# Will this change to a Trainium2 kernel pass its check?

The kernel runs 3 model parts in a row (beit, qwen317, starcoder3) on the 8 cores of one Trainium2 chip. It is written with Tile and Bass and kept as a source tree under src/, which a build step joins into one file. The check builds it, runs it in the instruction-level simulator with the race detector on, and compares the outputs with a reference. The source before the change passes.

## The change

~~~diff
--- a/src/beit/ln1.py
+++ b/src/beit/ln1.py
@@ -1,6 +1,6 @@
 from src.beit import fold, load
 from src.beit.config import FT, TILES
-from src.common import clock, stream
+from src.common import clock, consts, stream
 from src.common.counts import ROOT_LN1, STAT_LN1
 from src.common.kit import ACT, ADD, MUL, SUB
 SEMS = ("l_z", "l_st", "l_hn", "l_tr", "l_ev", "l_qk", "l_v", "l_qe", "l_ve")
@@ -45,6 +45,8 @@
         if i < TILES:
             nc.wait_ge(s["stat"], STAT_LN1 + i + 1)
             nc.activation(k.sb("b_rs")[:, i : i + 1], k.sb("b_mv")[:, i, 1:2], ACT.Sqrt, bias=k.sb("eps6")[:]).then_inc(s["root"], 1)
+        if i == 0:
+            consts.loads(k, nc, 1, 3)
         if i != 1 and i <= TILES:
             n = max(i - 1, 0)
             nc.wait_ge(s["l_tr"], n + 1)
--- a/src/beit/load.py
+++ b/src/beit/load.py
@@ -2,7 +2,7 @@
 from src.beit.config import ORDER, SLOT, TILES
 from src.common.consts import VECS, column
 from src.common.kit import ADD, MUL
-WQKV, BV, TOEP, WO, WUP, FILL, SMALL, WDOWN, END = 2, 8, 9, 10, 12, 13, 18, 25, 26
+WQKV, BV, TOEP, WO, WUP, SMALL, FILL, WDOWN, END = 2, 8, 9, 10, 12, 13, 20, 25, 26
 X = (0, 1, 5, 6, 7)
 SEMS = ("b_pre", "b_ga")
 MIXED = (("a_in", 80),)
@@ -16,18 +16,19 @@
     out.append((k.sb("b_toep")[:], bass.AP(bias[:, :].tensor, 0, [[1, 128], [1279, 2], [1, 1152]]), None))
     wo = rows(k, "beit_w_o")
     out += [(k.sb("b_wo")[:, j : j + 4, :], wo[:, j : j + 4, :], None) for j in (0, 4)]
-    out.append((k.sb("b_wup")[:], rows(k, "beit_w_up"), None))
-    assert len(out) == FILL
+    assert len(out) == WUP
     return out
 def loads(k, pid):
     x = k.ins["beit_x"]
-    out = [(k.sb(name)[:], k.ins[src][:].partition_broadcast(80), None) for name, src in (("b_bo", "beit_b_o"), ("b_lsa", "beit_ls_a"))]
+    out = [(k.sb("b_wup")[:], rows(k, "beit_w_up"), None)]
+    out += [(k.sb(name)[:], k.ins[src][:].partition_broadcast(80), None) for name, src in (("b_bo", "beit_b_o"), ("b_lsa", "beit_ls_a"))]
     for i in ORDER:
         a = SLOT[i]
         out.append((k.sb("b_xown")[a * 16 : (a + 1) * 16, :], x[bass.ds(pid * 16 + i * 128, 16), :], None))
-    out.append((k.sb("b_wdown")[:], rows(k, "beit_w_down"), MIXED))
-    assert len(out) == END - SMALL
+    assert len(out) == FILL - WUP
     return out
+def down_load(k):
+    return [(k.sb("b_wdown")[:], rows(k, "beit_w_down"), (("l_qe", 3 * TILES), ("l_ve", TILES)))]
 def by_eight(w):
     return w.rearrange("(p j) c -> p j c", j=8)
 def gains(k, engine):
--- a/src/beit/mlp.py
+++ b/src/beit/mlp.py
@@ -2,7 +2,7 @@
 from src.beit.config import EARLY, FT, GROUPS, MT, TILES
 from src.beit.oproj import RESIDUAL
 from src.common import clock, exchange, stream
-from src.common.consts import column
+from src.common.consts import VECS, column
 from src.common.kit import ACT
 SEMS = ("u_m", "u_g", "d_o", "d_ed", "d_ea", "d_sent")
 REMOTE = ("d_in0", "d_in1", "d_in2")
@@ -12,6 +12,7 @@
     if g == 0:
         clock.spin(k, 3, 10)
         stream.landed(k, nc, load.WUP)
+        nc.wait_ge(s["c_d"], VECS[2])
     nc.wait_ge(s[f"h_in{g}"], exchange.LANDED)
     for m in range(MT):
         if g:
--- a/src/beit/plan.py
+++ b/src/beit/plan.py
@@ -7,7 +7,7 @@
     folded, _ = stack(W1 + 35_328, ("b_wf", (128, 3, 8, 128), BF), ("b_bvb", (128, 128), F32), ("b_vrow", (1, 128), F32), ("b_one", (1, 128), F32),
                       ("b_kb", (128, 1), F32))
     weights2, _ = stack(ACTS + 40_960, ("b_p", (128, 3, 640), BF))
-    packs, _ = stack(ACTS + 55_296, ("vec_rows0", (128, 128), BF), ("vec_rows1", (128, 128), BF), ("vec_rows2", (128, 128), BF))
+    packs, _ = stack(ACTS + 55_296, ("vec_rows0", (128, 128), BF), ("vec_rows1", (128, 128), BF))
     first, _ = stack(ACTS, ("b_x", (128, 5, 1024), BF), ("b_hT", (128, 8, 640), BF))
     attn, end = stack(ACTS + 20_480, ("b_qT", (128, 2, 640), BF), ("b_kT", (128, 640), BF), ("b_v", (128, 5, 128), BF),
                       ("b_pT", (128, 2, 640), BF), ("b_mix", (128, 5, 128), BF), ("b_gb", (128, 2, 8), BF), ("b_g32", (128, 8), F32))
--- a/src/common/consts.py
+++ b/src/common/consts.py
@@ -7,7 +7,7 @@
 )
 WIDTH = tuple(sum(n for _, n in pack) for pack in PACKS)
 SEMS = ("c_pool", "c_d", "c_v0", "c_v1", "c_v2", "c_p")
-VECS = (7, 8, 9)
+VECS = (7, 8, 12)
 PLACE = ((3, 600), (2, 0), (2, 64))
 MASKED = -1e30
 def rows():
@@ -22,11 +22,12 @@
                 return k.sb(f"vecs{p}")[:, at + j : at + j + n]
             at += count
     raise KeyError(name)
-def loads(k, engine, p):
+def loads(k, engine, p, first=0, last=None):
     at = 0
-    for name, n in PACKS[p]:
+    for m, (name, n) in enumerate(PACKS[p]):
         src = k.ins[name][:].rearrange("(j f) -> j f", f=128)
-        engine.dma_start(out=k.sb(f"vec_rows{p}")[at : at + n, :], in_=src).then_inc(k.sem[f"c_v{p}"], 16)
+        if first <= m and (last is None or m < last):
+            engine.dma_start(out=k.sb(f"vec_rows{p}")[at : at + n, :], in_=src).then_inc(k.sem[f"c_v{p}"], 16)
         at += n
 def pool(k):
     nc, s = k.nc.gpsimd, k.sem["c_pool"]
@@ -44,7 +45,7 @@
 def turned(k, p):
     return k.bank_bf(PLACE[p][0])[:, PLACE[p][1] : PLACE[p][1] + WIDTH[p]]
 def vecs_dve(k, p):
-    k.nc.vector.wait_ge(k.sem["c_p"], 3 if p else 1)
+    k.nc.vector.wait_ge(k.sem["c_p"], p + 1)
     k.nc.vector.tensor_copy(k.sb(f"vecs{p}")[:], turned(k, p)).then_inc(k.sem["c_d"], 1)
 def dve_late(k):
     nc, s, ident = k.nc.vector, k.sem, k.sb("ident")
@@ -52,7 +53,7 @@
     nc.tensor_copy(k.sb("ident32")[:], ident[:]).then_inc(s["c_d"], 1)
     with k.nc.allow_low_precision("sums of zeros and one 1 are exact"):
         nc.tensor_reduce(k.sb("pick")[:], ident[:].rearrange("p (r q) -> p q r", q=16), axis=FREE, op=ADD).then_inc(s["c_d"], 1)
-    nc.wait_ge(s["c_d"], 11)
+    nc.wait_ge(s["c_d"], 10)
     nc.tensor_copy(k.sb("spread")[:, 112:128], k.sb("pick")[:]).then_inc(s["c_d"], 1)
 def pe(k, p):
     nc, s, n = k.nc.tensor, k.sem, WIDTH[p]
--- a/src/qwen/load.py
+++ b/src/qwen/load.py
@@ -1,25 +1,25 @@
-from src.beit.load import END as BEIT_END, FILL, MIXED, SMALL, rows
+from src.beit.load import END as BEIT_END, FILL, MIXED, WDOWN as BEIT_WDOWN, rows
 from src.common.kit import MUL
 WQ = FILL
 WKV = WQ + 1
-WO = BEIT_END + 2
-WDOWN = WO + 3
+WO = BEIT_END + 1
+WDOWN = WO + 4
 END = WDOWN + 6
-GATE_UP = (WKV + 2, WKV + 3, BEIT_END, BEIT_END + 1, WO + 1, WO + 2)
+GATE_UP = (WKV + 2, WKV + 3, BEIT_END, WO + 1, WO + 2, WO + 3)
 SEMS = ("q_small_in", "q_gain")
 def gate_up(k, c, n, credits):
     return k.sb("q_wgu")[:, c, :, n * 256 : (n + 1) * 256], rows(k, f"qwen317_w_{('gate', 'up')[n]}")[:, :, c * 256 : (c + 1) * 256], credits
 def first_loads(k):
     out = [(k.sb("q_wqkv")[:, :, lo : lo + n], rows(k, f"qwen317_w_{name}"), None) for name, lo, n in (("q", 0, 256), ("k", 256, 128), ("v", 384, 128))]
     out += [gate_up(k, 0, 0, None), gate_up(k, 0, 1, None)]
-    assert len(out) == SMALL - FILL
+    assert len(out) == BEIT_WDOWN - FILL
     return out
 def loads(k):
     normed, handed, joined = (("h_in1", 16),), (("y_in1", 16), ("ss_in1", 16)), (("h2_in0", 16),)
-    out = [gate_up(k, 1, 0, MIXED), gate_up(k, 1, 1, MIXED), (k.sb("q_wo")[:], rows(k, "qwen317_w_o"), normed),
+    out = [gate_up(k, 1, 0, MIXED), (k.sb("q_wo")[:], rows(k, "qwen317_w_o"), normed), gate_up(k, 1, 1, handed),
            gate_up(k, 2, 0, handed), gate_up(k, 2, 1, handed)]
     down = rows(k, "qwen317_w_down")
-    out += [(k.sb("q_wdown")[:, m, :], down[:, m, :], handed if m < 3 else joined) for m in range(6)]
+    out += [(k.sb("q_wdown")[:, m, :], down[:, m, :], handed if m < 2 else joined) for m in range(6)]
     assert len(out) == END - BEIT_END
     return out
 def small_sp(k):
@@ -30,10 +30,10 @@
         k.nc.sync.dma_start(out=k.sb("q_gnrow")[0:1, n * 128 : (n + 1) * 128], in_=k.ins[f"qwen317_g_{name}"][:].unsqueeze(0)).then_inc(s, 16)
 def gains_pe(k):
     k.nc.tensor.wait_ge(k.sem["q_small_in"], 64)
-    k.nc.tensor.matmul(k.bank(6)[:, 0:256], k.sb("ones")[0:1, :], k.sb("q_gnrow")[0:1, :], start=True, stop=True).then_inc(k.sem["q_gain"], 1)
+    k.nc.tensor.matmul(k.bank(2)[:, 256:512], k.sb("ones")[0:1, :], k.sb("q_gnrow")[0:1, :], start=True, stop=True).then_inc(k.sem["q_gain"], 1)
 def gains_dve(k):
     k.nc.vector.wait_ge(k.sem["q_gain"], 1)
-    k.nc.vector.tensor_copy(k.sb("q_gn")[:].rearrange("p n c -> p (n c)"), k.bank(6)[:, 0:256]).then_inc(k.sem["q_gain"], 1)
+    k.nc.vector.tensor_copy(k.sb("q_gn")[:].rearrange("p n c -> p (n c)"), k.bank(2)[:, 256:512]).then_inc(k.sem["q_gain"], 1)
 def tables_pool(k):
     nc, cs, gn, tab = k.nc.gpsimd, k.sb("q_cs"), k.sb("q_gn"), k.sb("q_tab")
     nc.wait_ge(k.sem["o_d"], 13)
--- a/src/qwen/plan.py
+++ b/src/qwen/plan.py
@@ -13,7 +13,7 @@
     attn2, _ = stack(W1, ("q_opart", (128, 2, 2048), BF))
     attn3, end = stack(ACTS + 45_568, ("b_hg", (128, 2, 256), BF), ("q_mixT", (128, 2, 2, 128), BF))
     attn4, end = stack(ACTS + 49_152, ("q_tab", (128, 2, 4, 3, 64), F32))
-    gains, _ = stack(ACTS + 56_064, ("q_gnrow", (1, 256), BF))
+    rows, _ = stack(W2 + 73_728, ("vec_rows2", (128, 128), BF), ("q_gnrow", (1, 256), BF))
     wide = [row for name in ("q_h_all", "q_h2_all") for row in stack(ACTS, (f"{name}0", (128, 8, 256), BF))[0] + stack(ACTS + 33_792, (f"{name}1", (128, 8, 256), BF))[0]]
     recv, _ = stack(ACTS + 4_096, ("q_recv_o", (128, 2, 2048), BF))
     recv2, _ = stack(W2, ("q_recv", (128, 2, 2048), BF))
@@ -24,5 +24,5 @@
                       *mlp.ROWS, ("r_sq", (128, 2, 256), F32), ("r_g", (128, 2, 384), F32), ("r_tok", (128, 2, 64), F32), ("r_rs", (128, 2, 16), F32),
                       ("s_mom", (128, 2, 48), F32), ("s_h", (128, 2, 384), BF))
     assert end <= ACTS + 58_880, end - ACTS
-    return weights + early + attn + attn2 + attn3 + attn4 + gains + recv + recv2 + wide + inputs + tok + part + acts
+    return weights + early + attn + attn2 + attn3 + attn4 + rows + recv + recv2 + wide + inputs + tok + part + acts
 
--- a/src/sections/first.py
+++ b/src/sections/first.py
@@ -18,9 +18,9 @@
     b_ln1.pe(k)
     b_attn.pe(k)
     consts.pe(k, 1)
+    b_oproj.pe(k)
     consts.pe(k, 2)
     q_load.gains_pe(k)
-    b_oproj.pe(k)
     b_mlp.up_pe(k, 0)
     b_mlp.down_pe(k, 0)
     b_mlp.down_pe(k, 1)
@@ -54,6 +54,7 @@
 def act(k):
     b_load.gains(k, k.nc.scalar)
     consts.loads(k, k.nc.scalar, 0)
+    consts.loads(k, k.nc.scalar, 1, 0, 3)
     b_ln1.act(k)
     b_attn.act(k)
     b_oproj.act(k)
@@ -88,11 +89,11 @@
     b_ln1.dve(k)
     b_attn.dve(k)
     consts.vecs_dve(k, 1)
-    consts.vecs_dve(k, 2)
     consts.dve_late(k)
     b_load.small_dve(k)
+    b_oproj.dve(k)
     q_load.gains_dve(k)
-    b_oproj.dve(k)
+    consts.vecs_dve(k, 2)
     b_mlp.down_dve(k, 0)
     b_mlp.down_dve(k, 1)
     for a in (0, 1):
@@ -125,8 +126,8 @@
 def pool(k):
     consts.pool(k)
     b_fold.scale_pool(k)
+    b_oproj.residual_pool(k)
     b_attn.pool(k)
-    b_oproj.residual_pool(k)
     b_oproj.pool(k)
     q_load.tables_pool(k)
     b_mlp.down_pool(k, 0)
@@ -145,10 +146,10 @@
     q_oproj.empty_pool(k, 1)
 def sp(k):
     stream.issue(k, b_load.first_loads(k), 0)
+    stream.issue(k, b_load.loads(k, k.nc.sync.partition_id()), b_load.WUP)
     stream.issue(k, q_load.first_loads(k), b_load.FILL)
-    consts.loads(k, k.nc.sync, 1)
+    stream.issue(k, b_load.down_load(k), b_load.WDOWN)
+    q_load.small_sp(k)
     consts.loads(k, k.nc.sync, 2)
-    q_load.small_sp(k)
-    stream.issue(k, b_load.loads(k, k.nc.sync.partition_id()), b_load.SMALL)
     stream.issue(k, q_load.loads(k), b_load.END, b_load.END)
 
~~~

## Review

The diff moves vec_rows2 out of the packs stack in src/beit/plan.py and changes wait counts in src/common/consts.py. Which increments of c_d, c_p and c_v exist, and in what order do the PE and DVE functions of consts.py use the rows and banks?

~~~text
$ cat -n src/common/consts.py | sed -n '1,75p'
1	from concourse import mybir
2	from src.common.kit import ADD, BF, F32, FREE
3	PACKS = (
4	    (("beit_b_q", 1), ("beit_b_k", 1)),
5	    (("beit_g_m", 8), ("beit_b_m", 8), ("beit_b_up", 4), ("beit_b_down", 8), ("beit_ls_m", 8)),
6	    (("qwen317_g_a", 16), ("qwen317_g_m", 16), ("starcoder3_g_m", 24), ("starcoder3_b_m", 24), ("starcoder3_b_up", 6)),
7	)
8	WIDTH = tuple(sum(n for _, n in pack) for pack in PACKS)
9	SEMS = ("c_pool", "c_d", "c_v0", "c_v1", "c_v2", "c_p")
10	VECS = (7, 8, 9)
11	PLACE = ((3, 600), (2, 0), (2, 64))
12	MASKED = -1e30
13	def rows():
14	    return [("ident", (128, 128), BF), ("flip", (128, 128), BF), ("pick", (128, 16), BF), ("spread", (128, 240), BF), ("ident32", (128, 128), F32), ("ones", (128, 128), BF),
15	            *((f"vecs{p}", (128, w), F32) for p, w in enumerate(WIDTH)),
16	            ("mask", (128, 128), BF), ("warm", (128, 8), F32), ("ones32", (128, 1), F32), ("twos32", (128, 1), F32), ("eps6", (128, 1), F32), ("eps5", (128, 1), F32)]
17	def column(k, name, j, n=1):
18	    for p, pack in enumerate(PACKS):
19	        at = 0
20	        for other, count in pack:
21	            if other == name:
22	                return k.sb(f"vecs{p}")[:, at + j : at + j + n]
23	            at += count
24	    raise KeyError(name)
25	def loads(k, engine, p):
26	    at = 0
27	    for name, n in PACKS[p]:
28	        src = k.ins[name][:].rearrange("(j f) -> j f", f=128)
29	        engine.dma_start(out=k.sb(f"vec_rows{p}")[at : at + n, :], in_=src).then_inc(k.sem[f"c_v{p}"], 16)
30	        at += n
31	def pool(k):
32	    nc, s = k.nc.gpsimd, k.sem["c_pool"]
33	    for name in ("ident", "flip", "mask"):
34	        nc.memset(k.sb(name)[:], 0.0).then_inc(s, 1)
35	    differ, least = mybir.AluOpType.not_equal, mybir.AluOpType.is_ge
36	    for n, (name, step, base, op, fill) in enumerate((("ident", -1, 0, differ, 1.0), ("flip", 1, -127, differ, 1.0), ("mask", -1, 0, least, MASKED))):
37	        t = k.sb(name)[:]
38	        nc.wait_ge(s, n + 1)
39	        nc.affine_select(out=t, in_=t, pattern=[[step, 128]], compare_op=op, fill=fill, base=base, channel_multiplier=1).then_inc(s, 1)
40	def dve(k):
41	    nc, s = k.nc.vector, k.sem
42	    for name, value in (("eps6", 1e-6), ("eps5", 1e-5), ("ones", 1.0), ("ones32", 1.0), ("twos32", 2.0), ("spread", 0.0)):
43	        nc.memset(k.sb(name)[:], value).then_inc(s["c_d"], 1)
44	def turned(k, p):
45	    return k.bank_bf(PLACE[p][0])[:, PLACE[p][1] : PLACE[p][1] + WIDTH[p]]
46	def vecs_dve(k, p):
47	    k.nc.vector.wait_ge(k.sem["c_p"], 3 if p else 1)
48	    k.nc.vector.tensor_copy(k.sb(f"vecs{p}")[:], turned(k, p)).then_inc(k.sem["c_d"], 1)
49	def dve_late(k):
50	    nc, s, ident = k.nc.vector, k.sem, k.sb("ident")
51	    nc.wait_ge(s["c_pool"], 4)
52	    nc.tensor_copy(k.sb("ident32")[:], ident[:]).then_inc(s["c_d"], 1)
53	    with k.nc.allow_low_precision("sums of zeros and one 1 are exact"):
54	        nc.tensor_reduce(k.sb("pick")[:], ident[:].rearrange("p (r q) -> p q r", q=16), axis=FREE, op=ADD).then_inc(s["c_d"], 1)
55	    nc.wait_ge(s["c_d"], 11)
56	    nc.tensor_copy(k.sb("spread")[:, 112:128], k.sb("pick")[:]).then_inc(s["c_d"], 1)
57	def pe(k, p):
58	    nc, s, n = k.nc.tensor, k.sem, WIDTH[p]
59	    nc.wait_ge(s["c_pool"], 4)
60	    nc.wait_ge(s[f"c_v{p}"], 16 * len(PACKS[p]))
61	    nc.transpose(turned(k, p), k.sb(f"vec_rows{p}")[0:n, :], k.sb("ident")[0:n, 0:n]).then_inc(s["c_p"], 1)
~~~

consts.py gives the old c_d order as six memsets, three vecs copies, ident32, pick, spread; c_v1 needs 80 over five DMAs; turned for packs 1 and 2 shares bank 2. Which lines across src/ wait on c_d, c_p or VECS, or touch bank 2?

~~~text
$ grep -rnE 'c_d"|c_p"|VECS|q_gain|small_sp|q_small_in|bank(_bf)?\(2\)|"spread"|"pick"|"ident32"' src
src/qwen/attn.py:12:        t = nc.transpose(k.bank_bf(2)[:, h * 128 : (h + 1) * 128], k.sb("q_qk")[:, a, h, :], k.sb("ident")[:])
src/qwen/attn.py:49:    nc.tensor_copy(k.sb("q_qkT")[:, a, :, :], k.bank_bf(2)[:, 0:384].rearrange("p (h t) -> p h t", h=3)).then_inc(s["q_td"], 1)
src/qwen/load.py:9:SEMS = ("q_small_in", "q_gain")
src/qwen/load.py:25:def small_sp(k):
src/qwen/load.py:26:    s = k.sem["q_small_in"]
src/qwen/load.py:32:    k.nc.tensor.wait_ge(k.sem["q_small_in"], 64)
src/qwen/load.py:33:    k.nc.tensor.matmul(k.bank(6)[:, 0:256], k.sb("ones")[0:1, :], k.sb("q_gnrow")[0:1, :], start=True, stop=True).then_inc(k.sem["q_gain"], 1)
src/qwen/load.py:35:    k.nc.vector.wait_ge(k.sem["q_gain"], 1)
src/qwen/load.py:36:    k.nc.vector.tensor_copy(k.sb("q_gn")[:].rearrange("p n c -> p (n c)"), k.bank(6)[:, 0:256]).then_inc(k.sem["q_gain"], 1)
src/qwen/load.py:40:    nc.wait_ge(k.sem["q_gain"], 2)
src/sections/third.py:5:USED = ("spread", "ident", "ones", "m_hid", "m_tok", "s_hx1", "s_bup", "s_wup", "s_wdown", "s_part", "s_recv", "s_res", *FIRST_USED)
src/sections/first.py:151:    q_load.small_sp(k)
src/sections/fourth.py:4:USED = ("spread", "s_recv", "s_res", "s_y2", *FIRST_USED)
src/common/rows.py:3:        mm = k.nc.tensor.matmul(ps[:, n * 16 : (n + 1) * 16], recv[:, n * 128 : (n + 1) * 128], k.sb("pick")[:], start=True, stop=True)
src/common/consts.py:9:SEMS = ("c_pool", "c_d", "c_v0", "c_v1", "c_v2", "c_p")
src/common/consts.py:10:VECS = (7, 8, 9)
src/common/consts.py:14:    return [("ident", (128, 128), BF), ("flip", (128, 128), BF), ("pick", (128, 16), BF), ("spread", (128, 240), BF), ("ident32", (128, 128), F32), ("ones", (128, 128), BF),
src/common/consts.py:42:    for name, value in (("eps6", 1e-6), ("eps5", 1e-5), ("ones", 1.0), ("ones32", 1.0), ("twos32", 2.0), ("spread", 0.0)):
src/common/consts.py:43:        nc.memset(k.sb(name)[:], value).then_inc(s["c_d"], 1)
src/common/consts.py:47:    k.nc.vector.wait_ge(k.sem["c_p"], 3 if p else 1)
src/common/consts.py:48:    k.nc.vector.tensor_copy(k.sb(f"vecs{p}")[:], turned(k, p)).then_inc(k.sem["c_d"], 1)
src/common/consts.py:52:    nc.tensor_copy(k.sb("ident32")[:], ident[:]).then_inc(s["c_d"], 1)
src/common/consts.py:54:        nc.tensor_reduce(k.sb("pick")[:], ident[:].rearrange("p (r q) -> p q r", q=16), axis=FREE, op=ADD).then_inc(s["c_d"], 1)
src/common/consts.py:55:    nc.wait_ge(s["c_d"], 11)
src/common/consts.py:56:    nc.tensor_copy(k.sb("spread")[:, 112:128], k.sb("pick")[:]).then_inc(s["c_d"], 1)
src/common/consts.py:61:    nc.transpose(turned(k, p), k.sb(f"vec_rows{p}")[0:n, :], k.sb("ident")[0:n, 0:n]).then_inc(s["c_p"], 1)
src/beit/fold.py:4:from src.common.consts import VECS, column
src/beit/fold.py:38:    nc.matmul(k.bank(2)[:, 0:128], k.sb("b_one")[0:1, :], k.sb("b_vrow")[0:1, :], start=True, stop=True).then_inc(s["w_b"], 1)
src/beit/fold.py:48:    nc.wait_ge(s["c_d"], VECS[0])
src/beit/fold.py:56:    nc.tensor_tensor(k.sb("b_bvb")[:], k.bank(2)[:, 0:128], k.sb("b_bv")[:], ADD).then_inc(s["w_d"], 1)
src/beit/load.py:3:from src.common.consts import VECS, column
src/beit/load.py:40:    nc.wait_ge(k.sem["c_d"], VECS[1])
src/beit/oproj.py:28:        t = nc.transpose(k.bank(6 + j // HALF)[:, j % HALF * OWN : (j % HALF + 1) * OWN], k.sb("b_x1")[:, j * 128 : (j + 1) * 128], k.sb("ident32")[0:OWN, 0:OWN])
src/star/mlp.py:46:        sel = k.sb("spread")[:, 112 - 16 * j : 240 - 16 * j]
~~~

The diff reorders calls in src/sections/first.py. What is the order of calls on PE there, and where do its moved calls stand?

~~~text
$ cat -n src/sections/first.py | sed -n '1,80p'
1	from src.beit import attn as b_attn
2	from src.beit import fold as b_fold
3	from src.beit import ln1 as b_ln1
4	from src.beit import load as b_load
5	from src.beit import mlp as b_mlp
6	from src.beit import oproj as b_oproj
7	from src.beit import tail as b_tail
8	from src.common import clock, consts, stream
9	from src.qwen import attn as q_attn
10	from src.qwen import load as q_load
11	from src.qwen import oproj as q_oproj
12	from src.qwen import qkv as q_qkv
13	def pe(k):
14	    k.nc.tensor.wait_ge(k.sem["c_pool"], 4)
15	    clock.spin(k, 3, 6)
16	    consts.pe(k, 0)
17	    clock.spin(k, 2, 3)
18	    b_ln1.pe(k)
19	    b_attn.pe(k)
20	    consts.pe(k, 1)
21	    consts.pe(k, 2)
22	    q_load.gains_pe(k)
23	    b_oproj.pe(k)
24	    b_mlp.up_pe(k, 0)
25	    b_mlp.down_pe(k, 0)
26	    b_mlp.down_pe(k, 1)
27	    b_mlp.up_pe(k, 1, lambda m: m % 2 and b_tail.reduce_pe(k, m // 2))
28	    b_tail.square_pe(k, 0)
29	    b_tail.square_pe(k, 1)
30	    b_mlp.down_pe(k, 2)
31	    q_qkv.pe(k, 0, 0, 16)
32	    q_qkv.pe(k, 1, 0, 8)
33	    q_attn.turn_pe(k, 0)
34	    q_qkv.pe(k, 1, 8, 12)
35	    q_attn.scores_pe(k, 0)
36	    q_qkv.pe(k, 1, 12, 16)
37	    b_mlp.down_pe(k, 3)
38	    q_attn.weights_pe(k, 0)
39	    q_attn.mix_pe(k, 0)
40	    q_oproj.pe(k, 0, 0, 2)
41	    q_attn.turn_pe(k, 1)
42	    q_oproj.pe(k, 0, 2, 4)
43	    q_attn.scores_pe(k, 1)
44	    b_mlp.down_pe(k, 4)
45	    q_attn.weights_pe(k, 1)
46	    q_attn.mix_pe(k, 1)
47	    q_oproj.sum_pe(k, 0)
48	    q_oproj.pe(k, 1, 0, 2)
49	    q_oproj.square_pe(k, 0)
50	    q_oproj.pe(k, 1, 2, 4)
51	    b_tail.late_pe(k)
52	    for a in range(5):
53	        b_tail.rows_pe(k, a)
54	def act(k):
55	    b_load.gains(k, k.nc.scalar)
56	    consts.loads(k, k.nc.scalar, 0)
57	    b_ln1.act(k)
58	    b_attn.act(k)
59	    b_oproj.act(k)
60	    b_mlp.up_act(k, 0)
61	    b_mlp.down_act(k, 0)
62	    b_mlp.down_act(k, 1)
63	    b_mlp.up_act(k, 1, 0, 2)
64	    b_tail.square_act(k, 0)
65	    b_mlp.up_act(k, 1, 2, 4)
66	    b_tail.square_act(k, 1)
67	    b_tail.square_out(k, 0)
68	    b_tail.square_out(k, 1)
69	    k.warm("Sqrt", 5)
70	    b_mlp.down_act(k, 2)
71	    q_qkv.root_act(k, 0)
72	    q_qkv.root_act(k, 1)
73	    q_qkv.empty_act(k, 0)
74	    q_attn.soft_act(k, 0)
75	    b_mlp.down_act(k, 3)
76	    q_qkv.empty_act(k, 1)
77	    q_oproj.empty_act(k, 0)
78	    q_attn.soft_act(k, 1)
79	    b_mlp.down_act(k, 4)
80	    k.warm("Sqrt", 2)
~~~

The grep shows c_d waits in fold.py line 48, beit/load.py line 40 and consts.py line 55, and src/sections/first.py calls b_oproj.pe after the packs on PE. One hazard is bank 2 under oproj. Which banks and waits does oproj use?

~~~text
$ cat -n src/beit/oproj.py | sed -n '1,80p'
1	from src.beit import load
2	from src.beit.config import FT, GROUPS, OWN, TILES
3	from src.common import clock, exchange, stream
4	from src.common.consts import column
5	from src.common.counts import ROOT_LN2, STAT_LN2
6	from src.common.kit import ACT, ADD, MUL, SUB
7	SEMS = ("o_p", "o_d", "o_a", "o_xb", "h_sent")
8	RESIDUAL = 19
9	QUARTERS, QUARTER = 4, 256
10	REMOTE = ("h_in0", "h_in1")
11	HALF = FT // 2
12	def pe(k):
13	    nc, s, ident, mixo, h2 = k.nc.tensor, k.sem, k.sb("ident"), k.sb("b_mixo"), k.sb("b_h2")
14	    clock.spin(k, 5, 10)
15	    nc.wait_ge(s["a_in"], exchange.LANDED * TILES)
16	    turn(nc, (k.bank_bf(0), k.bank_bf(1)), mixo, ident, s["o_p"])
17	    nc.wait_ge(s["o_d"], 1)
18	    nc.wait_ge(s["o_a"], 1)
19	    for n in range(QUARTERS):
20	        for j in range(FT):
21	            if n == 0 and j % HALF == 0:
22	                stream.landed(k, nc, load.WO + j // HALF)
23	            mm = nc.matmul(quarter(k, n), k.sb("b_mixT")[:, j, :], k.sb("b_wo")[:, j, n * QUARTER : (n + 1) * QUARTER], start=j == 0, stop=j == FT - 1)
24	        mm.then_inc(s["o_p"], 1)
25	    turn(nc, (k.bank_bf(4), k.bank_bf(5)), h2, ident, s["o_p"], ((s["o_d"], 15), (s["o_a"], 2)))
26	    nc.wait_ge(s["o_d"], 12)
27	    for j in range(FT):
28	        t = nc.transpose(k.bank(6 + j // HALF)[:, j % HALF * OWN : (j % HALF + 1) * OWN], k.sb("b_x1")[:, j * 128 : (j + 1) * 128], k.sb("ident32")[0:OWN, 0:OWN])
29	        if j % HALF == HALF - 1:
30	            t.then_inc(s["o_p"], 1)
31	def quarter(k, n):
32	    return k.bank(n)[0:OWN, 0:QUARTER]
33	def residual_pool(k):
34	    nc, s, xb = k.nc.gpsimd, k.sem["o_xb"], k.sb("b_xb")
35	    nc.wait_ge(k.sem["l_ve"], TILES)
36	    for n in range(7):
37	        stream.landed(k, nc, load.SMALL + n)
38	    nc.tensor_tensor(xb[:], k.sb("b_bo")[:], k.sb("b_lsa")[:], MUL).then_inc(s, 1)
39	    nc.wait_ge(s, 1)
40	    nc.tensor_tensor(xb[:], xb[:], k.sb("b_xown")[:], ADD).then_inc(s, 1)
41	def turn(nc, banks, src, ident, done, ready=None):
42	    for j in range(FT):
43	        if ready and j % HALF == 0:
44	            nc.wait_ge(*ready[j // HALF])
45	        t = nc.transpose(banks[j // HALF][:, j % HALF * OWN : (j % HALF + 1) * OWN], src[:, j * 128 : (j + 1) * 128], ident[0:OWN, 0:OWN])
46	        if j % HALF == HALF - 1:
47	            t.then_inc(done, 1)
48	def dve(k):
49	    nc, s, x1, xb = k.nc.vector, k.sem, k.sb("b_x1"), k.sb("b_xb")
50	    bn, mv, rs = k.sb("b_bn")[0:OWN], k.sb("b_mv")[0:OWN], k.sb("b_rs")[0:OWN]
51	    nc.wait_ge(s["o_p"], 1)
52	    nc.tensor_copy(k.sb("b_mixT")[:, 0:HALF, :], k.bank_bf(0)[:, 0 : HALF * OWN].rearrange("p (j t) -> p j t", t=OWN)).then_inc(s["o_d"], 1)
53	    nc.wait_ge(s["o_xb"], 2)
54	    for n in range(QUARTERS):
55	        at = slice(n * QUARTER, (n + 1) * QUARTER)
56	        nc.wait_ge(s["o_p"], 3 + n)
57	        nc.tensor_tensor(x1[:, at], quarter(k, n), k.sb("b_lsa")[:, at], MUL).then_inc(s["o_d"], 1)
58	        nc.wait_ge(s["o_d"], 3 * n + 2)
59	        nc.tensor_tensor(x1[:, at], x1[:, at], xb[:, at], ADD).then_inc(s["o_d"], 1)
60	        nc.wait_ge(s["o_d"], 3 * n + 3)
61	        nc.bn_stats(out=bn[:, n // 2, n % 2, :], in_=x1[:, at]).then_inc(s["o_d"], 1)
62	    nc.wait_ge(s["o_d"], 13)
63	    nc.bn_aggr(out=mv[:, 0, :], in_=bn[:, 0:2, :, :].rearrange("p a b c -> p (a b) c")).then_inc(s["stat"], 1)
64	    nc.wait_ge(s["root"], ROOT_LN2 + 1)
65	    nc.reciprocal(rs[:, 0:1], rs[:, 0:1]).then_inc(s["flip"], 1)
66	    nc.wait_ge(s["flip"], ROOT_LN2 + 1)
67	    nc.scalar_tensor_tensor(rs[:, 1:2], mv[:, 0, 0:1], -1.0, rs[:, 0:1], MUL, MUL).then_inc(s["o_d"], 1)
68	    nc.tensor_scalar(k.sb("b_h2")[:, 0:512], x1[:, 0:512], mv[:, 0, 0:1], rs[:, 0:1], SUB, MUL).then_inc(s["o_d"], 1)
69	    nc.wait_ge(s["o_p"], 8)
70	    turned = k.bank_bf(4, 2).rearrange("p (h x) -> p h x", h=2)[:, :, 0 : HALF * OWN].rearrange("p h (j t) -> p h j t", t=OWN)
71	    for g, (lo, hi) in enumerate(GROUPS):
72	        n = 16 * (hi - lo)
73	        tmp, out = (k.sb(f"b_h2{name}{g}")[:].rearrange("p (h j) t -> p h j t", h=2) for name in ("s", "T"))
74	        gain, bias = (column(k, f"beit_{name}_m", 0, FT).rearrange("p (h j) -> p h j", h=2).unsqueeze(3).to_broadcast([128, 2, HALF, n]) for name in ("g", "b"))
75	        nc.tensor_tensor(tmp, turned[:, :, :, 16 * lo : 16 * hi], gain, MUL).then_inc(s["o_d"], 1)
76	        nc.wait_ge(s["o_d"], 16 + 2 * g)
77	        nc.tensor_tensor(out, tmp, bias, ADD).then_inc(s["o_d"], 1)
78	    for h in range(2):
79	        nc.wait_ge(s["o_p"], 9 + h)
80	        src = k.bank(6 + h)[:, 0 : HALF * OWN].rearrange("p (j a q) -> p a j q", j=HALF, q=16)
~~~

Lines 19 to 32 put quarter 2 on bank 2 behind o_d at 1, lines 52 to 61 bring o_d to 12 only after the reader of quarter 2, and vecs_dve(1) stands ahead on DVE. The placement hazard: which tiles share bytes with b_x, b_xb and b_wdown?

~~~text
$ cat -n src/beit/plan.py | sed -n '1,45p'
1	from src.common.arena import stack
2	from src.common.kit import BF, F32
3	from src.common.layout import ACTS, TAIL, W1
4	def plan():
5	    weights, _ = stack(W1, ("b_toep", (128, 2, 1152), BF), ("b_wqkv", (128, 3, 8, 128), BF), ("b_wo", (128, 8, 1024), BF),
6	                       ("b_wup", (128, 8, 512), BF), ("b_wdown", (128, 4, 1024), BF))
7	    folded, _ = stack(W1 + 35_328, ("b_wf", (128, 3, 8, 128), BF), ("b_bvb", (128, 128), F32), ("b_vrow", (1, 128), F32), ("b_one", (1, 128), F32),
8	                      ("b_kb", (128, 1), F32))
9	    weights2, _ = stack(ACTS + 40_960, ("b_p", (128, 3, 640), BF))
10	    packs, _ = stack(ACTS + 55_296, ("vec_rows0", (128, 128), BF), ("vec_rows1", (128, 128), BF), ("vec_rows2", (128, 128), BF))
11	    first, _ = stack(ACTS, ("b_x", (128, 5, 1024), BF), ("b_hT", (128, 8, 640), BF))
12	    attn, end = stack(ACTS + 20_480, ("b_qT", (128, 2, 640), BF), ("b_kT", (128, 640), BF), ("b_v", (128, 5, 128), BF),
13	                      ("b_pT", (128, 2, 640), BF), ("b_mix", (128, 5, 128), BF), ("b_gb", (128, 2, 8), BF), ("b_g32", (128, 8), F32))
14	    assert end <= ACTS + 30_720
15	    ring, _ = stack(ACTS + 30_720, ("b_h", (128, 5, 1024), BF))
16	    mlp, end = stack(ACTS, ("b_h2T_all0", (128, 8, 8, 32), BF), ("b_h2T_all1", (128, 8, 8, 48), BF), ("b_recv", (128, 5, 1024), BF), ("b_part", (128, 5, 1024), BF),
17	                     ("b_hidT1", (128, 4, 384), BF), ("b_hidT0", (128, 4, 256), BF), ("b_h2", (80, 1024), BF), ("b_h2T0", (128, 8, 32), BF), ("b_h2T1", (128, 8, 48), BF),
18	                     ("b_ylate", (128, 3, 8, 16), F32))
19	    assert end <= ACTS + 40_960
20	    scaled = stack(ACTS + 55_296, ("b_h2s0", (128, 8, 32), F32))[0] + stack(ACTS + 56_832, ("b_h2s1", (128, 8, 48), F32))[0]
21	    keep, end = stack(ACTS + 40_960, ("b_x1", (80, 1024), F32), ("b_xb", (80, 1024), F32), ("b_bo", (80, 1024), BF),
22	                      ("b_lsa", (80, 1024), BF), ("b_mixo", (80, 1024), BF), ("b_mixT", (128, 8, 80), BF), ("b_bv", (128, 128), BF),
23	                      ("b_xown", (80, 1024), BF), ("b_bn", (128, 5, 2, 6), F32), ("b_mv", (128, 5, 2), F32), ("b_rs", (128, 5), F32),
24	                      ("b_nmax", (128, 10), F32), ("b_sum", (128, 10), F32), ("b_rec", (128, 10), F32), ("b_q8", (128, 1), F32),
25	                      ("b_bdl", (128, 8), F32), ("b_lsmT", (128, 8), F32), ("b_xbT", (128, 5, 8, 16), F32), ("b_y0T", (128, 5, 128), BF),
26	                      ("b_ytmp", (128, 2, 8, 16), F32), ("b_ysq", (128, 2, 128), BF), ("b_y0", (128, 5, 128), BF))
27	    assert end <= TAIL, end - ACTS
28	    return weights + weights2 + packs + folded + first + attn + ring + mlp + scaled + keep
~~~

The diff also edits the plan for qwen, where vec_rows2 and q_gnrow go to W2 + 73,728. Which qwen tiles are placed at W2 or near ACTS + 55,296, and how far do they reach?

~~~text
$ cat -n src/qwen/plan.py | sed -n '1,40p'
1	from src.common import mlp
2	from src.common.arena import stack
3	from src.common.kit import BF, F32
4	from src.common.layout import ACTS, TAIL, W1, W2
5	def plan():
6	    weights, end = stack(W2, ("q_wqkv", (128, 16, 512), BF), ("q_wo", (128, 2, 2048), BF), ("q_wgu", (128, 3, 16, 512), BF), ("q_wdown", (128, 6, 2048), BF))
7	    assert end == ACTS
8	    early, end = stack(TAIL, ("q_ss", (16, 2), F32), ("q_ss_all", (128, 2), F32), ("q_cs", (128, 2, 2, 64), BF), ("q_gn", (128, 2, 128), BF))
9	    attn, end = stack(W1, ("q_hT0", (128, 16, 128), BF), ("q_hT1", (128, 16, 128), BF), ("q_un", (128, 2, 512), F32), ("q_rope", (128, 4, 3, 64), F32),
10	                      ("q_qk", (128, 2, 3, 128), BF), ("q_qkT", (128, 2, 3, 128), BF), ("q_junk", (128, 3, 128), BF), ("q_v", (128, 2, 128), BF), ("q_p", (128, 2, 2, 256), BF),
11	                      ("q_pT", (128, 2, 4, 128), BF), ("q_small", (128, 64), F32))
12	    assert end <= W1 + 27_136
13	    attn2, _ = stack(W1, ("q_opart", (128, 2, 2048), BF))
14	    attn3, end = stack(ACTS + 45_568, ("b_hg", (128, 2, 256), BF), ("q_mixT", (128, 2, 2, 128), BF))
15	    attn4, end = stack(ACTS + 49_152, ("q_tab", (128, 2, 4, 3, 64), F32))
16	    gains, _ = stack(ACTS + 56_064, ("q_gnrow", (1, 256), BF))
17	    wide = [row for name in ("q_h_all", "q_h2_all") for row in stack(ACTS, (f"{name}0", (128, 8, 256), BF))[0] + stack(ACTS + 33_792, (f"{name}1", (128, 8, 256), BF))[0]]
18	    recv, _ = stack(ACTS + 4_096, ("q_recv_o", (128, 2, 2048), BF))
19	    recv2, _ = stack(W2, ("q_recv", (128, 2, 2048), BF))
20	    inputs = stack(ACTS + 20_480, ("q_hx0", (128, 16, 128), BF))[0] + stack(ACTS + 26_624, ("q_hx1", (128, 16, 128), BF))[0]
21	    tok, _ = stack(TAIL + 64, ("m_tok", (128, 2, 256), BF))
22	    part, _ = stack(ACTS + 12_288, ("q_part", (128, 2, 2048), BF))
23	    acts, end = stack(ACTS + 40_960, ("q_x1T", (128, 2, 256), F32), ("q_h2T", (128, 2, 256), BF), ("q_y1T", (128, 2, 384), BF), ("q_y1", (128, 2, 256), BF),
24	                      *mlp.ROWS, ("r_sq", (128, 2, 256), F32), ("r_g", (128, 2, 384), F32), ("r_tok", (128, 2, 64), F32), ("r_rs", (128, 2, 16), F32),
25	                      ("s_mom", (128, 2, 48), F32), ("s_h", (128, 2, 384), BF))
26	    assert end <= ACTS + 58_880, end - ACTS
27	    return weights + early + attn + attn2 + attn3 + attn4 + gains + recv + recv2 + wide + inputs + tok + part + acts
~~~

The diff uses stream.issue and stream.landed with shifted slot numbers, and the stack helper with W2 and ACTS. How are slots, semaphores and credits defined across src/common?

~~~text
$ grep -rnE '^(W1|W2|ACTS|QUEUES|LANES|RING|def |[A-Z0-9_, ]+ = )|wait_ge|dma_start' src/common
src/common/clock.py:1:def spin(k, bank, count):
src/common/kit.py:2:BF = mybir.dt.bfloat16
src/common/kit.py:3:F32 = mybir.dt.float32
src/common/kit.py:4:ADD, SUB, MUL = mybir.AluOpType.add, mybir.AluOpType.subtract, mybir.AluOpType.mult
src/common/kit.py:5:MAX = mybir.AluOpType.max
src/common/kit.py:6:FREE = mybir.AxisListType.X
src/common/kit.py:7:ACT = mybir.ActivationFunctionType
src/common/kit.py:8:CORES = 8
src/common/arena.py:3:SIZE = 212_832
src/common/arena.py:4:def nbytes(shape, dtype):
src/common/arena.py:17:def stack(offset, *rows):
src/common/arena.py:23:def psum_tensor(nc):
src/common/stream.py:2:RUN = 512
src/common/stream.py:3:def names():
src/common/stream.py:5:def issue(k, loads, first, first_short=1 << 30):
src/common/stream.py:9:            sp.wait_ge(k.sem[f"ring{n % RING}"], 16 * (n // RING))
src/common/stream.py:12:            sp.wait_ge(k.sem[name], count)
src/common/stream.py:13:        sp.dma_start(out=out, in_=src, max_dma_last_dim=RUN if long else None).then_inc(k.sem[f"ring{n % RING}"], 16)
src/common/stream.py:14:def landed(k, engine, n):
src/common/stream.py:15:    engine.wait_ge(k.sem[f"ring{n % RING}"], 16 * (n // RING + 1))
src/common/mlp.py:3:CHUNKS, CHUNK = 3, 256
src/common/mlp.py:4:SEMS = ("m_o", "m_u", "m_s", "m_h", "m_t", "m_e", "m_d", "m_ed", "m_ea", "p_sent")
src/common/mlp.py:5:REMOTE = ("p_in0", "p_in1", "p_in2", "p_in3", "p_last")
src/common/mlp.py:6:ROWS = [("m_hid", (128, 2, 6, 128), BF), ("m_silu", (128, 2, CHUNK), BF)]
src/common/mlp.py:7:FIRST_BANK = 2
src/common/mlp.py:8:def order_dve(k, M, a):
src/common/mlp.py:10:    nc.wait_ge(s[f"{M.arrived}{a}"], exchange.LANDED)
src/common/mlp.py:12:        nc.wait_ge(s["p_sent"], M.sent)
src/common/mlp.py:14:        nc.wait_ge(s["d_sent"], 5 * exchange.SENT)
src/common/mlp.py:19:def ordered(k, M, a, j):
src/common/mlp.py:21:        k.nc.tensor.wait_ge(k.sem["m_o"], M.order + M.tiles // 4 * a + j // 4 + 1)
src/common/mlp.py:22:def turn_pe(k, M, u):
src/common/mlp.py:24:    nc.wait_ge(s["m_h"], n + 1)
src/common/mlp.py:25:    nc.wait_ge(s["m_e"], n)
src/common/mlp.py:27:        nc.wait_ge(s["m_ed"], (M.first + M.chunks * a) // 2)
src/common/mlp.py:31:def turn_dve(k, M, u):
src/common/mlp.py:33:    nc.wait_ge(s["m_t"], n + 1)
src/common/mlp.py:35:        nc.wait_ge(s["m_d"], M.before * (a + 1))
src/common/mlp.py:37:def down_pe(k, M, a, last_turn):
src/common/mlp.py:42:            nc.wait_ge(s["m_ea" if c % 2 else "m_ed"], (n - 4) // 2 + 1)
(101 lines in all)
~~~

The plans put b_wdown at W1 + 35,328 (4,608 + 6,144 + 16,384 + 8,192), over folded's b_wf, b_bvb, b_vrow, b_one and b_kb, and vec_rows2 inside q_wdown row 0. Of clock, stream and arena only the lines that match the grep were printed. Who increments l_qe and l_ve, and do they total 15 and 5 after the last reads?

~~~text
$ cat -n src/beit/ln1.py | sed -n '1,80p'
1	from src.beit import fold, load
2	from src.beit.config import FT, TILES
3	from src.common import clock, stream
4	from src.common.counts import ROOT_LN1, STAT_LN1
5	from src.common.kit import ACT, ADD, MUL, SUB
6	SEMS = ("l_z", "l_st", "l_hn", "l_tr", "l_ev", "l_qk", "l_v", "l_qe", "l_ve")
7	def dve(k):
8	    nc, s = k.nc.vector, k.sem
9	    x, bn, mv = k.sb("b_x"), k.sb("b_bn"), k.sb("b_mv")
10	    for i in range(TILES + 4):
11	        if i < TILES:
12	            stream.landed(k, nc, load.X[i])
13	            for c in range(2):
14	                nc.bn_stats(out=bn[:, i, c, :], in_=x[:, i, c * 512 : (c + 1) * 512]).then_inc(s["l_st"], 1)
15	            nc.wait_ge(s["l_st"], 2 * i + 2)
16	            nc.bn_aggr(out=mv[:, i, :], in_=bn[:, i, :, :]).then_inc(s["stat"], 1)
17	        if i == 0:
18	            fold.first_dve(k)
19	            normalize(k, 0)
20	        if 2 <= i <= TILES:
21	            normalize(k, i - 1)
22	        if i == 3:
23	            fold.bias_dve(k)
24	        if i == 4:
25	            fold.value_dve(k)
26	        if i >= 4:
27	            n = i - 4
28	            nc.wait_ge(s["l_v"], n + 1)
29	            if n == 0:
30	                nc.wait_ge(s["w_d"], 5)
31	            nc.tensor_tensor(k.sb("b_v")[:, n, :], k.bank(6 + n % 2)[:, 0:128], k.sb("b_bvb")[:], ADD).then_inc(s["l_ve"], 1)
32	def normalize(k, n):
33	    nc, s, rs = k.nc.vector, k.sem, k.sb("b_rs")[:, n : n + 1]
34	    nc.wait_ge(s["root"], ROOT_LN1 + n + 1)
35	    nc.reciprocal(rs, rs).then_inc(s["flip"], 1)
36	    nc.wait_ge(s["flip"], ROOT_LN1 + n + 1)
37	    nc.tensor_scalar(k.sb("b_h")[:, n, :], k.sb("b_x")[:, n, :], k.sb("b_mv")[:, n, 0:1], rs, SUB, MUL).then_inc(s["l_hn"], 1)
38	def zeros_dve(k):
39	    for head in range(2):
40	        other = slice(64 - head * 64, 128 - head * 64)
41	        k.nc.vector.memset(k.sb("b_qT")[other, head, :], 0.0).then_inc(k.sem["l_z"], 1)
42	def act(k):
43	    nc, s, hT = k.nc.scalar, k.sem, k.sb("b_hT")
44	    for i in range(TILES + 3):
45	        if i < TILES:
46	            nc.wait_ge(s["stat"], STAT_LN1 + i + 1)
47	            nc.activation(k.sb("b_rs")[:, i : i + 1], k.sb("b_mv")[:, i, 1:2], ACT.Sqrt, bias=k.sb("eps6")[:]).then_inc(s["root"], 1)
48	        if i != 1 and i <= TILES:
49	            n = max(i - 1, 0)
50	            nc.wait_ge(s["l_tr"], n + 1)
51	            nc.activation(hT[:, :, n * 128 : (n + 1) * 128], k.bank_bf(n % 2).rearrange("p (j t) -> p j t", j=FT), ACT.Copy).then_inc(s["l_ev"], 1)
52	        if i == 1:
53	            fold.scale_act(k)
54	        if i >= 3:
55	            n = i - 3
56	            ps, at = k.bank(4 + n % 2), slice(n * 128, (n + 1) * 128)
57	            nc.wait_ge(s["l_qk"], 2 * n + 2)
58	            if n == 0:
59	                nc.wait_ge(s["w_d"], 3)
60	            for head in range(2):
61	                own = slice(head * 64, head * 64 + 64)
62	                nc.activation(k.sb("b_qT")[own, head, at], ps[own, 0:128], ACT.Identity, bias=k.sb("b_q8")[own], scale=0.125).then_inc(s["l_qe"], 1)
63	            nc.activation(k.sb("b_kT")[:, at], ps[:, 128:256], ACT.Identity, bias=k.sb("b_kb")[:]).then_inc(s["l_qe"], 1)
64	def pe(k):
65	    nc, s, h, hT, w = k.nc.tensor, k.sem, k.sb("b_h"), k.sb("b_hT"), k.sb("b_wf")
66	    for i in range(TILES + 1):
67	        if i < TILES:
68	            nc.wait_ge(s["l_hn"], i + 1)
69	            if i >= 2:
70	                nc.wait_ge(s["l_ev"], i - 1)
71	            for j in range(FT):
72	                t = nc.transpose(k.bank_bf(i % 2)[:, j * 128 : (j + 1) * 128], h[:, i, j::FT], k.sb("ident")[:])
73	            t.then_inc(s["l_tr"], 1)
74	        if i == 0:
75	            fold.bias_pe(k)
76	            clock.spin(k, 2, 4)
77	        if i == 3:
78	            fold.value_pe(k)
79	        if i >= 1:
80	            n = i - 1
~~~

The fold tiles lie under b_wdown, whose credit changes from a_in at 80. Which engines write and read b_wf, b_bvb, b_vrow, b_one and b_kb in fold.py, and behind which waits?

~~~text
$ cat -n src/beit/fold.py | sed -n '1,75p'
1	from src.beit import load
2	from src.beit.config import FT
3	from src.common import consts, stream
4	from src.common.consts import VECS, column
5	from src.common.kit import ACT, ADD, F32, MUL
6	SEMS = ("w_pool", "w_act", "w_b", "w_d")
7	ON_ACT = (1, 3, 5, 7)
8	def ready(k, engine, n=3):
9	    for m in range(n):
10	        stream.landed(k, engine, load.WQKV + m)
11	def scale_pool(k):
12	    nc, s = k.nc.gpsimd, k.sem
13	    nc.wait_ge(s["w_d"], 1)
14	    ready(k, nc)
15	    for j in range(FT):
16	        if j not in ON_ACT:
17	            nc.tensor_scalar(k.sb("b_wf")[:, :, j, :], k.sb("b_wqkv")[:, :, j, :], k.sb("b_g32")[:, j : j + 1], 0.0, MUL, ADD).then_inc(s["w_pool"], 1)
18	def scale_act(k):
19	    nc, s = k.nc.scalar, k.sem
20	    nc.wait_ge(s["w_d"], 1)
21	    ready(k, nc)
22	    for j in ON_ACT:
23	        nc.activation(k.sb("b_wf")[:, :, j, :], k.sb("b_wqkv")[:, :, j, :], ACT.Copy, scale=k.sb("b_g32")[:, j : j + 1]).then_inc(s["w_act"], 1)
24	def bias_pe(k):
25	    nc, s, w, b = k.nc.tensor, k.sem, k.sb("b_wqkv"), k.sb("b_gb")[:, 1, :]
26	    nc.wait_ge(s["w_d"], 1)
27	    ready(k, nc)
28	    for n in range(2):
29	        for j in range(FT):
30	            mm = nc.matmul(k.bank(3)[:, n : n + 1], w[:, n, j, :], b[:, j : j + 1], start=j == 0, stop=j == FT - 1)
31	    mm.then_inc(s["w_b"], 1)
32	    for j in range(FT):
33	        mm = nc.matmul(k.bank(3)[0:1, 128:256], b[:, j : j + 1], w[:, 2, j, :], start=j == 0, stop=j == FT - 1)
34	    mm.then_inc(s["w_b"], 1)
35	def value_pe(k):
36	    nc, s = k.nc.tensor, k.sem
37	    nc.wait_ge(s["w_d"], 4)
38	    nc.matmul(k.bank(2)[:, 0:128], k.sb("b_one")[0:1, :], k.sb("b_vrow")[0:1, :], start=True, stop=True).then_inc(s["w_b"], 1)
39	def first_dve(k):
40	    nc, s = k.nc.vector, k.sem
41	    nc.wait_ge(s["b_ga"], 32)
42	    nc.memset(k.sb("b_one")[0:1, :], 1.0)
43	    nc.tensor_copy(k.sb("b_g32")[:], k.sb("b_gb")[:, 0, :]).then_inc(s["w_d"], 1)
44	def bias_dve(k):
45	    nc, s = k.nc.vector, k.sem
46	    nc.wait_ge(s["w_b"], 2)
47	    consts.vecs_dve(k, 0)
48	    nc.wait_ge(s["c_d"], VECS[0])
49	    nc.tensor_scalar(k.sb("b_q8")[:], k.bank(3)[:, 0:1], column(k, "beit_b_q", 0), 0.125, ADD, MUL).then_inc(s["w_d"], 1)
50	    nc.tensor_scalar(k.sb("b_kb")[:], k.bank(3)[:, 1:2], column(k, "beit_b_k", 0), 0.0, ADD, ADD).then_inc(s["w_d"], 1)
51	    nc.tensor_copy(k.sb("b_vrow")[0:1, :], k.bank(3)[0:1, 128:256]).then_inc(s["w_d"], 1)
52	def value_dve(k):
53	    nc, s = k.nc.vector, k.sem
54	    nc.wait_ge(s["w_b"], 3)
55	    stream.landed(k, nc, load.BV)
56	    nc.tensor_tensor(k.sb("b_bvb")[:], k.bank(2)[:, 0:128], k.sb("b_bv")[:], ADD).then_inc(s["w_d"], 1)
~~~

The diff adds a wait for c_d at VECS[2] in mlp.py. Which function and engine holds it, and which banks do up_pe and down_pe write after it?

~~~text
$ cat -n src/beit/mlp.py | sed -n '8,85p'
8	REMOTE = ("d_in0", "d_in1", "d_in2")
9	PAIR = (4, 6, 6, 6, 6)
10	def up_pe(k, g, after=lambda m: None):
11	    nc, s, (lo, hi) = k.nc.tensor, k.sem, GROUPS[g]
12	    if g == 0:
13	        clock.spin(k, 3, 10)
14	        stream.landed(k, nc, load.WUP)
15	    nc.wait_ge(s[f"h_in{g}"], exchange.LANDED)
16	    for m in range(MT):
17	        if g:
18	            nc.wait_ge(s["u_g"], m + 1)
19	        for j in range(FT):
20	            rhs = k.sb(f"b_h2T_all{g}")[:, :, j, :].rearrange("p r (a q) -> p a r q", q=16)
21	            mm = nc.matmul(k.bank(m)[:, 0 : (hi - lo) * 128], k.sb("b_wup")[:, j, m * 128 : (m + 1) * 128], rhs, start=j == 0, stop=j == FT - 1)
22	        mm.then_inc(s["u_m"], 1)
23	        after(m)
24	def up_act(k, g, m0=0, m1=MT):
25	    nc, s, (lo, hi) = k.nc.scalar, k.sem, GROUPS[g]
26	    for m in range(m0, m1):
27	        nc.wait_ge(s["u_m"], MT * g + m + 1)
28	        nc.activation(k.sb(f"b_hidT{g}")[:, m, :], k.bank(m)[:, 0 : (hi - lo) * 128], ACT.Gelu_apprx_tanh, bias=column(k, "beit_b_up", m)).then_inc(s["u_g"], 1)
29	def down_pe(k, a):
30	    nc, s = k.nc.tensor, k.sem
31	    g = int(a >= EARLY)
32	    t = a - GROUPS[g][0]
33	    if a == 0:
34	        stream.landed(k, nc, load.WDOWN)
35	        nc.wait_ge(s["o_d"], RESIDUAL + 2 * TILES)
36	    for n, (beit, qwen) in enumerate((("d_ed", "x_ed"), ("d_ea", "x_ea"))):
37	        if a >= EARLY:
38	            nc.wait_ge(s[beit], a)
39	        if a == TILES - 1:
40	            nc.wait_ge(s[qwen], 2)
41	        for m in range(MT):
42	            if n == 0 and t == 0:
43	                nc.wait_ge(s["u_g"], MT * g + m + 1)
44	            mm = nc.matmul(k.bank(PAIR[a] + n), k.sb(f"b_hidT{g}")[:, m, t * 128 : (t + 1) * 128], k.sb("b_wdown")[:, m, n * 512 : (n + 1) * 512], start=m == 0, stop=m == MT - 1)
45	        mm.then_inc(s["d_o"], 1)
46	def down_dve(k, a):
47	    nc, s = k.nc.vector, k.sem
48	    if a == 0:
49	        nc.wait_ge(s["a_sent"], exchange.SENT * TILES)
50	    nc.wait_ge(s["d_o"], 2 * a + 1)
51	    nc.tensor_copy(k.sb("b_part")[:, a, 0:512], k.bank(PAIR[a])).then_inc(s["d_ed"], 1)
52	def down_act(k, a):
53	    nc, s = k.nc.scalar, k.sem
54	    if a == 0:
55	        nc.wait_ge(s["a_sent"], exchange.SENT * TILES)
56	    nc.wait_ge(s["d_o"], 2 * a + 2)
57	    nc.activation(k.sb("b_part")[:, a, 512:1024], k.bank(PAIR[a] + 1), ACT.Copy).then_inc(s["d_ea"], 1)
58	def down_pool(k, a):
59	    k.nc.gpsimd.wait_ge(k.sem["d_ed"], a + 1)
60	    k.nc.gpsimd.wait_ge(k.sem["d_ea"], a + 1)
61	    exchange.scatter(k, k.sb("b_recv")[:, a, :], k.sb("b_part")[:, a, :], "R (S q) f -> S (R q) f", f"d_in{min(a, EARLY)}", "d_sent")
~~~

ln1.py lines 62 and 63 give three l_qe per tile on ACT, line 31 one l_ve on DVE, and mlp.py line 21 shows up_pe writing banks m. Which lines in src/ place at W2, wait for qwen slots, or read vecs2?

~~~text
$ grep -rnE 'W2\b|GATE_UP|load\.W(O|DOWN|Q|KV)\b|RING\b|column\(k, "?f?"?(qwen|star)|column\(k, f|y_in|"ss_in' src
src/qwen/mlp.py:8:    down, down_load, part, recv = "q_wdown", load.WDOWN, "q_part", "q_recv"
src/qwen/mlp.py:13:        stream.landed(k, nc, load.GATE_UP[2 * c])
src/qwen/mlp.py:14:        stream.landed(k, nc, load.GATE_UP[2 * c + 1])
src/qwen/plan.py:4:from src.common.layout import ACTS, TAIL, W1, W2
src/qwen/plan.py:6:    weights, end = stack(W2, ("q_wqkv", (128, 16, 512), BF), ("q_wo", (128, 2, 2048), BF), ("q_wgu", (128, 3, 16, 512), BF), ("q_wdown", (128, 6, 2048), BF))
src/qwen/plan.py:19:    recv2, _ = stack(W2, ("q_recv", (128, 2, 2048), BF))
src/qwen/load.py:8:GATE_UP = (WKV + 2, WKV + 3, BEIT_END, BEIT_END + 1, WO + 1, WO + 2)
src/qwen/load.py:18:    normed, handed, joined = (("h_in1", 16),), (("y_in1", 16), ("ss_in1", 16)), (("h2_in0", 16),)
src/qwen/qkv.py:10:    nc.wait_ge(k.sem[f"y_in{a}"], exchange.LANDED)
src/qwen/qkv.py:19:            for n in (load.WQ, load.WKV, load.WKV + 1):
src/qwen/qkv.py:28:    nc.wait_ge(s[f"ss_in{a}"], exchange.LANDED)
src/qwen/oproj.py:12:        stream.landed(k, nc, load.WO)
src/qwen/oproj.py:56:    gain = rows.each_token(column(k, "qwen317_g_m", 0, FT), FT)
src/common/stream.py:1:from src.common.sems import RING
src/common/stream.py:4:    return [f"ring{n}" for n in range(RING)]
src/common/stream.py:8:        if n >= RING:
src/common/stream.py:9:            sp.wait_ge(k.sem[f"ring{n % RING}"], 16 * (n // RING))
src/common/stream.py:13:        sp.dma_start(out=out, in_=src, max_dma_last_dim=RUN if long else None).then_inc(k.sem[f"ring{n % RING}"], 16)
src/common/stream.py:15:    engine.wait_ge(k.sem[f"ring{n % RING}"], 16 * (n // RING + 1))
src/common/layout.py:3:W2 = W1 + 43_520
src/common/layout.py:4:ACTS = W2 + 98_304
src/common/sems.py:1:RING = 6
src/beit/tail.py:6:REMOTE = ("y_in0", "y_in1", "ss_in0", "ss_in1", "y0_in")
src/beit/tail.py:53:        op = nc.tensor_tensor(rows.tiles(out[:, n, :]), rows.tiles(k.sb("b_y0T")[:, a, :]), rows.each_token(column(k, "qwen317_g_a", 8 * n, 8), 8), MUL)
src/beit/tail.py:57:    exchange.spread(k, k.sb(f"q_h_all{a}")[:], k.sb("b_hg")[:, a, :], "R p t -> S p R t", f"y_in{a}", "y_sent")
src/beit/tail.py:60:    exchange.spread(k, k.sb("q_ss_all")[:, a : a + 1], k.sb("q_ss")[:, a : a + 1], "R q c -> S (R q) c", f"ss_in{a}", "y_sent")
src/beit/mlp.py:34:        stream.landed(k, nc, load.WDOWN)
src/beit/oproj.py:22:                stream.landed(k, nc, load.WO + j // HALF)
src/beit/oproj.py:74:        gain, bias = (column(k, f"beit_{name}_m", 0, FT).rearrange("p (h j) -> p h j", h=2).unsqueeze(3).to_broadcast([128, 2, HALF, n]) for name in ("g", "b"))
src/star/norm.py:84:        gain = rows.each_token(column(k, "starcoder3_g_m", lo, hi - lo), hi - lo)
src/star/norm.py:88:    nc.tensor_tensor(rows.tiles(h), rows.tiles(g), rows.each_token(column(k, "starcoder3_b_m", 0, FT), FT), ADD).then_inc(s["f_d"], 1)
src/star/mlp.py:11:    down, down_load, part, recv = "s_wdown", load.WDOWN, "s_part", "s_recv"
src/star/plan.py:3:from src.common.layout import ACTS, W1, W2
src/star/plan.py:7:    assert end <= W2
src/star/plan.py:8:    recv, end = stack(W2 + 8_192, ("s_recv", (128, 2, 3072), BF), ("s_y2", (128, 2, 384), BF), ("s_t", (128, 2, 256), F32))
src/star/plan.py:9:    assert end <= W2 + 24_576
src/star/plan.py:10:    down, _ = stack(W2 + 24_576, ("s_wdown", (128, 6, 3072), BF))
src/star/plan.py:11:    outs, end = stack(W2 + 73_728, ("y2_sb0", (128, 8, 384), BF), ("y2_sb1", (128, 8, 384), BF))
src/star/plan.py:13:    part, end = stack(W2 + 61_440, ("s_part", (128, 2, 3072), BF))
src/star/plan.py:14:    assert end == W2 + 73_728
~~~

The diff moves residual_pool ahead of b_attn.pool, and residual_pool waits for l_ve at TILES. What do PE, DVE and ACT wait for in attn.py, and does attention use tiles that the moved pool work touches?

~~~text
$ cat -n src/beit/attn.py | sed -n '1,80p'
1	from src.beit import load
2	from src.beit.config import ORDER, TILES
3	from src.common import clock, exchange, stream
4	from src.common.kit import ACT, FREE, MAX
5	UNITS, DEPTH = 2 * TILES, 3
6	SEMS = ("a_s", "a_max", "a_exp", "a_rec", "a_pt", "a_pd", "a_pa", "a_av", "a_mix", "a_sent")
7	REMOTE = ("a_in",)
8	def emptied(s, u):
9	    return (s["a_pa"], (u + 1) // 4) if u % 4 == 3 else (s["a_pd"], u + 1 - (u + 1) // 4)
10	def pe(k):
11	    nc, s, p, pT, v = k.nc.tensor, k.sem, k.sb("b_p"), k.sb("b_pT"), k.sb("b_v")
12	    clock.spin(k, 3, 3)
13	    nc.wait_ge(s["l_z"], 2)
14	    nc.wait_ge(s["l_qe"], 3 * TILES)
15	    nc.wait_ge(s["l_ve"], TILES)
16	    stream.landed(k, nc, load.TOEP)
17	    for u in range(DEPTH):
18	        scores(k, u)
19	    for u in range(UNITS):
20	        nc.wait_ge(s["a_exp"], u + 1)
21	        if u:
22	            nc.wait_ge(*emptied(s, u - 1))
23	        for c in range(TILES):
24	            tr = nc.transpose(k.bank_bf(6)[:, c * 128 : (c + 1) * 128], p[:, u % DEPTH, c * 128 : (c + 1) * 128], k.sb("ident")[:])
25	        tr.then_inc(s["a_pt"], 1)
26	        if u + DEPTH < UNITS:
27	            scores(k, u + DEPTH)
28	        nc.wait_ge(*emptied(s, u))
29	        if u:
30	            nc.wait_ge(s["a_mix"], u)
31	        head = u % 2 * 64
32	        for c in range(TILES):
33	            mm = nc.matmul(k.bank(7)[:, 0:64], pT[:, u % 2, c * 128 : (c + 1) * 128], v[:, c, head : head + 64], start=c == 0, stop=c == TILES - 1)
34	        mm.then_inc(s["a_av"], 1)
35	def scores(k, u):
36	    nc, i, head = k.nc.tensor, ORDER[u // 2], u % 2
37	    ps, u0 = banks(k, u), 512 - 128 * i
38	    for lo, hi in ((0, 512), (512, 640)):
39	        nc.matmul(ps[:, lo:hi], k.sb("flip")[:], k.sb("b_toep")[:, head, u0 + lo : u0 + hi], start=True, stop=False)
40	        mm = nc.matmul(ps[:, lo:hi], k.sb("b_qT")[:, head, i * 128 : (i + 1) * 128], k.sb("b_kT")[:, lo:hi], start=False, stop=True)
41	    mm.then_inc(k.sem["a_s"], 1)
42	def banks(k, u):
43	    return k.bank(2 * (u % DEPTH), 2)
44	def dve(k):
45	    nc, s = k.nc.vector, k.sem
46	    for u in range(-2, UNITS):
47	        if u + 2 < UNITS:
48	            n = u + 2
49	            nc.wait_ge(s["a_s"], n + 1)
50	            nc.tensor_reduce(k.sb("b_nmax")[:, n : n + 1], banks(k, n)[:, 0:640], axis=FREE, op=MAX, negate=True).then_inc(s["a_max"], 1)
51	        if u >= 0:
52	            nc.wait_ge(s["a_exp"], u + 1)
53	            nc.reciprocal(k.sb("b_rec")[:, u : u + 1], k.sb("b_sum")[:, u : u + 1]).then_inc(s["a_rec"], 1)
54	            if u % 4 != 3:
55	                nc.wait_ge(s["a_pt"], u + 1)
56	                if u >= 2:
57	                    nc.wait_ge(s["a_av"], u - 1)
58	                nc.tensor_copy(k.sb("b_pT")[:, u % 2, :], k.bank_bf(6)[:, 0:640]).then_inc(s["a_pd"], 1)
59	def act(k):
60	    nc, s = k.nc.scalar, k.sem
61	    for u in range(UNITS + 2):
62	        if u < UNITS:
63	            nc.wait_ge(s["a_max"], u + 1)
64	            if u >= DEPTH:
65	                nc.wait_ge(s["a_pt"], u - DEPTH + 1)
66	            nc.activation(k.sb("b_p")[:, u % DEPTH, :], banks(k, u)[:, 0:640], ACT.Exp, bias=k.sb("b_nmax")[:, u : u + 1],
67	                          accum_out=k.sb("b_sum")[:, u : u + 1]).then_inc(s["a_exp"], 1)
68	        if 1 <= u <= UNITS and u % 4 == 0:
69	            n = u - 1
70	            nc.wait_ge(s["a_pt"], n + 1)
71	            nc.wait_ge(s["a_av"], n - 1)
72	            nc.activation(k.sb("b_pT")[:, 1, :], k.bank_bf(6)[:, 0:640], ACT.Copy).then_inc(s["a_pa"], 1)
73	        if u >= 2:
74	            n = u - 2
75	            nc.wait_ge(s["a_av"], n + 1)
76	            nc.wait_ge(s["a_rec"], n + 1)
77	            nc.activation(k.sb("b_mix")[:, n // 2, n % 2 * 64 : n % 2 * 64 + 64], k.bank(7)[:, 0:64], ACT.Copy,
78	                          scale=k.sb("b_rec")[:, n : n + 1]).then_inc(s["a_mix"], 1)
79	def pool(k):
80	    for a in range(TILES):
~~~

stream.py uses RING 6, layout.py ends the b_wdown area at W2, and attn.py waits for l_qe 15 and l_ve 5 as the new credit does. The grep did not show the senders' wait chain or the rest of attn.pool. Does the check agree that each followed hazard stays ordered?

## Verdict

1. The change reorders loads, moves pack 2 and the gains after oproj, and moves residual_pool forward. 2. c_d: six memsets, vecs0 7, vecs1 8, ident32 9, pick 10, spread 11, vecs2 12; the waits 8, 10 and 12 match. c_p waits 2 and 3 match the PE order. 3. Bank 2: quarter 2 (oproj.py 19-32) was read before o_d 12, which PE awaits at line 26 before pack 2. up_pe writes bank 2 only after c_d 12, behind gains_dve on DVE. 4. vec_rows1 at ACTS + 55,552 lies under b_mixT (ACTS + 55,296); DVE writes that tile after o_p 1, behind PE's transpose. 5. vec_rows2 and q_gnrow lie in q_wdown row 0 (W2 + 16,384 + 8,192 + 49,152 = W2 + 73,728). Its load awaits y_in1 and ss_in1, likely behind this core's PE work; the sender chain was not read in full. 6. b_wdown (W1 + 35,328) covers b_wf, b_bvb, b_vrow, b_one and b_kb. l_qe 15 and l_ve 5 come after their last reads (ln1.py 31, 62-63). 7. residual_pool needs slots 13 to 19, which carry no credits, and l_ve from DVE; b_xb (ACTS + 45,056) lies past b_p (ends at ACTS + 44,800). 8. Slots 20-25, 26-36 and RING 6 agree with the renumbered constants. The weightiest risk is step 5, likely ordered.

Forecast: passes.

## The check

~~~text
tile_stack_beit_qwen317_starcoder3.py: 37 modules, 1760 lines
Relative error of output 0 in the simulator: 3.366e-03
Relative error of output 1 in the simulator: 4.791e-03
Relative error of output 2 in the simulator: 5.373e-03
1 passed
~~~

## What the pass rests on

The check passed, with relative errors of at most 5.373e-03 on three outputs, so the followed hazards did not fire. The wait for c_d at VECS[2] in up_pe is the line left between the late DVE copies and the up matmuls on bank 2. Does the kernel fail without that wait?

The wait for c_d at 12 in up_pe keeps PE from writing bank 2 before DVE has run gains_dve and vecs_dve for pack 2, both of which read bank 2 after b_oproj.dve. The wait for h_in0 does not cover those two copies, which follow b_oproj.dve on DVE. Without the wait for c_d, the up matmul for m equal to 2 writes columns 0 to 255 of bank 2 over the turned pack 2, unordered with the DVE copy.

~~~diff
--- a/src/beit/mlp.py
+++ b/src/beit/mlp.py
@@ -12,7 +12,6 @@
     if g == 0:
         clock.spin(k, 3, 10)
         stream.landed(k, nc, load.WUP)
-        nc.wait_ge(s["c_d"], VECS[2])
     nc.wait_ge(s[f"h_in{g}"], exchange.LANDED)
     for m in range(MT):
         if g:
~~~

A data race: the race detector likely reports a RaceCondition on PSUM bank 2 between the PE matmul of up_pe and the DVE tensor_copy of vecs_dve for pack 2.

~~~text
tile_stack_beit_qwen317_starcoder3.py: 37 modules, 1759 lines
E   concourse.bass_interp.WorkerRaceCondition: Worker process crashed during simulation: 1 (exit code 1), 2 (exit code 1), 3 (exit code 1), 4 (exit code 1), 5 (exit code 1), 6 (exit code 1), 7 (exit code 1), 8 (exit code 1)
E   Worker 1 raised bass_rust.PsumBankConflict: PSUM bank conflict (core 0): PE WRITE(psum_all) and the earlier DVE READ(psum_all) both use PSUM bank 2, partitions 0-31, and nothing orders them: the earlier instruction is DVE instruction #112 and engine PE is only synchronized with DVE instructions through #98. Two engines may not access one 2048-byte PSUM bank within the same 32-partition quadrant at the same time, reads included and whether or not their bytes overlap (here partitions 0-127 on DVE and 0-127 on PE): the bank is one single-ported RAM per partition and the hardware does not arbitrate. On trn2 the NEFF runs to completion and NRT reports TRAINIUM_NC_ERROR_TYPE_PSUM_COLLISION (NRT_EXEC_COMPLETED_WITH_ERR, code 1004), a colliding read can return corrupted data and a colliding Activation or DVE write is mostly dropped; measured for every pairing of a PE write, an Activation read or write and a DVE read or write in one block, clean across quadrants and across banks. Order the two with a semaphore wait, or put them on different banks. (neuron-cc's scheduler fences such pairs,
E   Prior Instruction I-2440 : DVE TensorCopy wait:S[c_p]>=3 out=[dt.float32@timed_kernel/vecs2_103_set:[[86, 128], [1, 86]]] in=[dt.bfloat16@psum_all_set+2112:[[8192, 128], [1, 86]]]  update:S[c_d]++1 layer=timed_kernel
E   Current Instruction I-1173 :  PE Matmult out=[dt.float32@psum_all_set+1024:[[4096, 128], [1, 256]]] in=[dt.bfloat16@timed_kernel/b_h2T_all0_133_set:[[2048, 128], [16, 2], [256, 8], [1, 16]], dt.bfloat16@timed_kernel/b_wup_113_set+256:[[4096, 128], [1, 128]]] start_tensor_calc=True stop_tensor_calc=False tile_size=(128, 128) tile_position=(0, 0)  layer=timed_kernel
E   Prior READ AP: PhysicalAccessPattern(ap=[[8192, 128], [1, 86]], offset=2112, dtype=dt.bfloat16, dynamic_ap_info=None, memref='psum_all', memsetref='psum_all_set', shape_register=None, bass_ap=None)
E   Current WRITE AP: PhysicalAccessPattern(ap=[[4096, 128], [1, 256]], offset=1024, dtype=dt.float32, dynamic_ap_info=None, memref='psum_all', memsetref='psum_all_set', shape_register=None, bass_ap=None)
E   Prior Instruction Traceback:
E     File "test_sim_stack_beit_qwen317_starcoder3.py", line 1161, in test_tile_stack_beit_qwen317_starcoder3
E       _rtest()
E     File "test_sim_stack_beit_qwen317_starcoder3.py", line 867, in test_tile_stack_beit_qwen317_starcoder3
E       _ret = tile_stack_beit_qwen317_starcoder3_kernel(tc, ins, outs)
E     File "src/main.py:60, in tile_stack_beit_qwen317_starcoder3_kernel
E       sections_first__dve(k)
E     File "src/sections/first.py:96, in sections_first__dve
E       common_consts__vecs_dve(k, 2)
E     File "src/common/consts.py:49, in common_consts__vecs_dve
E       k.nc.vector.tensor_copy(k.sb(f"vecs{p}")[:], common_consts__turned(k, p)).then_inc(k.sem["c_d"], 1)
E   Current Instruction Traceback:
E     File "test_sim_stack_beit_qwen317_starcoder3.py", line 1161, in test_tile_stack_beit_qwen317_starcoder3
E       _rtest()
E     File "test_sim_stack_beit_qwen317_starcoder3.py", line 867, in test_tile_stack_beit_qwen317_starcoder3
E       _ret = tile_stack_beit_qwen317_starcoder3_kernel(tc, ins, outs)
E     File "src/main.py:56, in tile_stack_beit_qwen317_starcoder3_kernel
E       sections_first__pe(k)
E     File "src/sections/first.py:24, in sections_first__pe
E       beit_mlp__up_pe(k, 0)
E     File "src/beit/mlp.py:21, in beit_mlp__up_pe
E       mm = nc.matmul(k.bank(m)[:, 0 : (hi - lo) * 128], k.sb("b_wup")[:, j, m * 128 : (m + 1) * 128], rhs, start=j == 0, stop=j == beit_config__FT - 1)
E   (The other workers' errors are in this exception's `raised`, and on stderr.)
1 failed
~~~

## Why

The change puts gains_dve and vecs_dve for pack 2 after b_oproj.dve on DVE, and both copies read bank 2. In src/beit/mlp.py, up_pe for group 0 now waits for c_d at 12, the count that the pack 2 copy reaches, before its matmuls, and those for m equal to 2 write bank 2. With that wait the check passed; without it, the run raised PsumBankConflict on bank 2 between such a matmul and that copy. The runs do not isolate the other moves, such as b_wdown's new credits or vec_rows2 inside q_wdown.

In this kernel, the matmuls that overwrite pack 2's turned rows in bank 2 held where a semaphore wait put them behind DVE's copy of those rows, and failed where up_pe's wait for c_d was removed.

Read before the verdict: src/common/consts.py:1-75, src/sections/first.py:1-80, src/beit/oproj.py:1-80, src/beit/plan.py:1-45, src/qwen/plan.py:1-40, src/beit/ln1.py:1-80, src/beit/fold.py:1-75, src/beit/mlp.py:8-85, src/beit/attn.py:1-80.
